# Will this change to a Trainium2 kernel pass its check?

The kernel runs 3 model parts in a row (tinystar, lstm, stablelm) on the 8 cores of one Trainium2 chip. It is written with Tile and Bass and kept as a source tree under src/, which a build step joins into one file. The check builds it, runs it in the instruction-level simulator with the race detector on, and compares the outputs with a reference. The source before the change passes.

## The change

~~~diff
--- a/src/lstm/plan.py
+++ b/src/lstm/plan.py
@@ -12,13 +12,13 @@
         Region("l.c0raw", 128 * 2, "begin", "begin"),
         Region("l.cell", c.SEQS * 4, "begin", "end"),
         Region("l.xown", 2 * c.X_BLOCKS * c.CHUNK * 2, "hand", "hand"),
-        Region("l.x0", x, "t1.up", "early"),
-        Region("l.x1", x, "t1.up", "values"),
-        Region("l.trail", c.KB * c.ROWS * 2, "t1.up", "end"),
+        Region("l.x0", x, "t1.up0", "early"),
+        Region("l.x1", x, "t1.up0", "values"),
+        Region("l.trail", c.KB * c.ROWS * 2, "t1.up0", "end"),
         Region("l.slice", 2 * c.SLOTS * c.CHUNK * 2, "hand", "end"),
         Region("l.mine", 128 * 2, "hand", "early"),
         Region("l.part", 5 * 128 * 2, "values", "end"),
-        Region("l.wos", c.KB * 128 * 2, "t1.down2", "end"),
+        Region("l.wos", c.KB * 128 * 2, "t1.down5", "end"),
         Region("l.bos", 128 * 2, "begin", "end"),
     ]
 
--- a/src/schedule.py
+++ b/src/schedule.py
@@ -15,7 +15,10 @@
 from src.stablelm.layer import StableLm
 from src.tinystar import plan as tinystar_plan
 from src.tinystar.layer import TinyStar
-STAGES = ["begin", "t0.att", "t0.up", "t0.down", "t1.att", "t1.up", "t1.down", "t1.down2", "hand", "early", "qkv", "scores", "values", "end"]
+STAGES = ["begin"]
+for _l in range(2):
+    STAGES += [f"t{_l}.att"] + [f"t{_l}.{_part}{_i}" for _part in ("up", "down") for _i in range(6)]
+STAGES += ["hand", "early", "qkv", "scores", "values", "end"]
 STATE = 7.5
 def regions():
     return consts.regions() + tinystar_plan.regions() + lstm_plan.regions() + stablelm_plan.regions()
@@ -51,10 +54,9 @@
     stream.issue(stable.keys.loads("t1.att"))
     tiny.attend(1)
     env.exchange.open(lstm.shared() + stable.shared() + homes, 16)
-    stream.issue(stable.keys.loads("t1.up"))
-    tiny.mlp(1, meanwhile=lambda: stable.keys.turn(15))
-    stream.issue(stable.keys.loads("t1.down"))
-    stream.issue(stable.keys.loads("t1.down2"))
+    tiny.mlp(1, meanwhile=lambda: stable.keys.turn(12))
+    stream.issue(stable.keys.loads("t1.down0"))
+    stream.issue(stable.w.qkv_loads())
     stream.issue(lstm.weight_slice())
 def steps(env, tiny, lstm, stable, y0, y1, outs):
     nc, rows = env.nc, tiny.result()
@@ -114,10 +116,9 @@
         stable.open()
         env.stream.hold(there)
         env.stream.issue(lstm.x_slice())
-        env.stream.issue(stable.w.qkv_loads())
         env.stream.trickle()
         env.stream.issue(stable.value_loads("hand"))
-        stable.keys.turn(8)
+        stable.keys.turn(10)
         weave.add(0, recurrence())
         weave.run()
         env.stream.pump(1e9)
--- a/src/stablelm/config.py
+++ b/src/stablelm/config.py
@@ -9,6 +9,7 @@
 RES = 4
 PIECES = 16
 PER = SEQS // PIECES
-KEYS_BY = (("t1.att", 6), ("t1.up", 8), ("t1.down", 12), ("t1.down2", 16))
+KEYS_BY = (("t1.att", 6), ("t1.up1", 9), ("t1.up3", 12), ("t1.up5", 15), ("t1.down0", 16))
 VALUES_BY = (("hand", 3), ("scores", 12), ("values", 16))
+WEIGHTS_FROM = ("t1.down1", "t1.down2", "t1.down3", "t1.down4")
 
--- a/src/stablelm/plan.py
+++ b/src/stablelm/plan.py
@@ -8,7 +8,7 @@
         Region("s.stack", 128 * 2, "begin", "begin"),
         Region("s.cols", 32 * 4, "begin", "qkv"),
         Region("s.turn", 2 * c.TURN * 4, "begin", "qkv"),
-        Region("s.x", c.HALF * 2, "t1.up", "end"),
+        Region("s.x", c.HALF * 2, "t1.up0", "end"),
         Region("s.hat", c.HALF * 2, "qkv", "qkv"),
         Region("s.h", c.KB * c.SEQS * 2, "qkv", "qkv"),
         Region("s.qk", 2 * c.SHARD * 4, "qkv", "qkv"),
@@ -26,11 +26,11 @@
         Region("s.half", c.HEADS * c.SEQS * 4, "values", "values"),
         Region("s.odd", c.HEADS * c.SEQS * 4, "values", "values"),
         Region("s.mix", 2 * c.SEQS * 2, "values", "values"),
-        Region("s.all", 16 * c.SEQS * 2, "t1.up", "end"),
-        Region("s.ys", 8 * c.SHARD * 2, "t1.up", "end"),
+        Region("s.all", 16 * c.SEQS * 2, "t1.up0", "end"),
+        Region("s.ys", 8 * c.SHARD * 2, "t1.up0", "end"),
         Region("s.res", c.SHARD * 2, "qkv", "end"),
     ]
-    out += [Region(f"s.wqkv{q}", c.KB // 4 * 3 * c.SHARD * 2, "t1.down", "qkv") for q in range(4)]
+    out += [Region(f"s.wqkv{q}", c.KB // 4 * 3 * c.SHARD * 2, c.WEIGHTS_FROM[q], "qkv") for q in range(4)]
     since = lambda table, i: next(stage for stage, n in table if i < n)
     out += [Region(f"s.k{i}", piece, since(c.KEYS_BY, max(i - 1, 0)), "scores") for i in range(c.PIECES + 1)]
     out += [Region(f"s.v{i}", piece, since(c.VALUES_BY, i), "values") for i in range(c.PIECES)]
--- a/src/tinystar/config.py
+++ b/src/tinystar/config.py
@@ -9,6 +9,7 @@
 HB = HIDDEN // P
 PIECES = 6
 DOWN_BLOCKS = HB // PIECES
+UP_COLS = DOWN_BLOCKS * P
 GROUP = 4
 GROUPS = HEADS // GROUP
 MASK_ROW, PEAK_ROW = 64, 96
--- a/src/tinystar/load.py
+++ b/src/tinystar/load.py
@@ -56,9 +56,9 @@
         yield self.o, [(self.o[:], blocks(w("w_o")), 3)]
     def up_loads(self):
         for i in range(c.PIECES):
-            t = self.env.arena.tile(f"t.wup{self.l}.{i}", [P, c.HIDDEN], BF16)
+            t = self.env.arena.tile(f"t.wup{self.l}.{i}", [P, c.KB, c.UP_COLS], BF16)
             self.up.append(t)
-            yield t, [(t[:], self.source("w_up")[i * P : (i + 1) * P, :], 2)]
+            yield t, [(t[:], blocks(self.source("w_up")[:, i * c.UP_COLS : (i + 1) * c.UP_COLS]), 2)]
     def down_loads(self):
         n = c.DOWN_BLOCKS * P
         for i in range(len(self.down), c.PIECES):
--- a/src/tinystar/mlp.py
+++ b/src/tinystar/mlp.py
@@ -3,12 +3,11 @@
 from src.tinystar import config as c
 BANKS = (2, 3, 4, 5)
 SUMS = ((0, slice(0, 512)), (1, slice(512, c.WIDTH)))
-EARLY = c.PIECES // 2
 class Mlp:
     def __init__(self, env):
         self.env = env
         self.ring = Ring(env, "up")
-        self.half, self.sums, self.added = (env.tc.alloc_semaphore(f"mlp_{n}") for n in ("half", "sums", "added"))
+        self.piece, self.sums, self.added = (env.tc.alloc_semaphore(f"mlp_{n}") for n in ("piece", "sums", "added"))
     def run(self, w, h, hid, x):
         env, nc = self.env, self.env.nc
         banks = [env.arena.bank(b, [P, P], F32, "up") for b in BANKS]
@@ -16,11 +15,14 @@
         with Section(env) as section:
             self.ring.open(section, banks, c.HB)
             self.up(w, h, hid)
-            section.finished(self.ring.full, c.HB, [h, *w.up])
+            for i in range(c.PIECES):
+                section.finished(self.ring.full, (i + 1) * c.DOWN_BLOCKS, [w.up[i]])
+            for i in range(c.PIECES - 1):
+                section.finished(self.piece, i + 1, [w.down[i]])
+            section.finished(self.ring.full, c.HB, [h])
             section.finished(self.ring.free, c.HB, [*banks, *env.biases.cols[1:]])
             self.down(w, hid, accs)
-            section.finished(self.half, 1, w.down[:EARLY])
-            section.finished(self.sums, 2, [hid, *w.down[EARLY:], env.biases.rows, env.consts.ones])
+            section.finished(self.sums, 2, [hid, w.down[-1], env.biases.rows, env.consts.ones])
             for n, (acc, cols) in enumerate(accs):
                 nc.vector.wait_ge(self.sums, n + 1)
                 nc.vector.tensor_add(x[:, cols], x[:, cols], acc[:]).then_inc(self.added, 1)
@@ -28,9 +30,9 @@
     def up(self, w, h, hid):
         nc, bias = self.env.nc, self.env.biases.col("b_up", w.l)
         for n in range(c.HB):
-            acc = self.ring.fill(n)
+            acc, at = self.ring.fill(n), n % c.DOWN_BLOCKS * P
             for k in range(c.KB):
-                last = nc.tensor.matmul(acc[:], lhsT=w.up[k][:, n * P : (n + 1) * P], rhs=h[:, k, :], start=k == 0, stop=k == c.KB - 1)
+                last = nc.tensor.matmul(acc[:], lhsT=w.up[n // c.DOWN_BLOCKS][:, k, at : at + P], rhs=h[:, k, :], start=k == 0, stop=k == c.KB - 1)
             self.ring.filled(last)
             self.ring.take(nc.scalar, n)
             self.ring.taken(nc.scalar.activation(hid[:, n, :], acc[:], ACT.Gelu_apprx_tanh, bias=bias[:, n : n + 1]))
@@ -38,19 +40,13 @@
         nc, (row, ones) = self.env.nc, self.env.biases.row("b_down", w.l)
         for acc, cols in accs:
             nc.tensor.matmul(acc[:], lhsT=ones, rhs=row[:, cols], start=True, stop=False)
-        middle = EARLY * c.DOWN_BLOCKS
-        order = [(b, half) for b in range(middle) for half in range(2)]
-        order += [(b, half) for half in range(2) for b in range(middle, c.HB)]
-        seen = 0
-        for b, half in order:
-            acc, cols = accs[half]
-            if b >= seen:
-                self.ring.wait_taken(nc.tensor, b)
-                seen = b + 1
-            rhs = w.down[b // c.DOWN_BLOCKS][:, b % c.DOWN_BLOCKS, cols]
-            mm = nc.tensor.matmul(acc[:], lhsT=hid[:, b, :], rhs=rhs, start=False, stop=b == c.HB - 1)
-            if (b, half) == (middle - 1, 1):
-                mm.then_inc(self.half, 1)
-            if b == c.HB - 1:
-                mm.then_inc(self.sums, 1)
+        for b in range(c.HB):
+            piece, at = w.down[b // c.DOWN_BLOCKS], b % c.DOWN_BLOCKS
+            self.ring.wait_taken(nc.tensor, b)
+            for acc, cols in accs:
+                mm = nc.tensor.matmul(acc[:], lhsT=hid[:, b, :], rhs=piece[:, at, cols], start=False, stop=b == c.HB - 1)
+                if b == c.HB - 1:
+                    mm.then_inc(self.sums, 1)
+            if at == c.DOWN_BLOCKS - 1 and b < c.HB - 1:
+                mm.then_inc(self.piece, 1)
 
--- a/src/tinystar/plan.py
+++ b/src/tinystar/plan.py
@@ -2,15 +2,15 @@
 from src.tinystar import config as c
 def regions():
     out = [
-        Region("t.x", c.WIDTH * 4, "begin", "t1.down2"),
+        Region("t.x", c.WIDTH * 4, "begin", "hand"),
         Region("t.xin", c.WIDTH * 2, "begin", "t0.att"),
-        Region("t.hat", c.WIDTH * 2, "begin", "t1.up"),
-        Region("t.h", c.WIDTH * 2, "begin", "t1.up"),
+        Region("t.hat", c.WIDTH * 2, "begin", "t1.up5"),
+        Region("t.h", c.WIDTH * 2, "begin", "t1.up5"),
         Region("t.q", c.HEADS * 128 * 2, "begin", "t1.att"),
         Region("t.own", 2 * 128 * 2, "begin", "t1.att"),
         Region("t.v", 10 * 128 * 2, "begin", "t1.att"),
         Region("t.mix", c.WIDTH * 2, "begin", "t1.att"),
-        Region("t.hid", c.HIDDEN * 2, "t0.up", "t1.down2"),
+        Region("t.hid", c.HIDDEN * 2, "t0.up0", "t1.down5"),
         Region("t.which", 16 * 64 * 4, "begin", "begin"),
         Region("t.inv0", 2048, "begin", "t1.att"),
         Region("t.inv1", 2048, "begin", "t1.att"),
@@ -18,25 +18,23 @@
         Region("t.kv", 8 * 128 * 2, "begin", "t1.att"),
         Region("t.raw0", 8 * 256 * 2, "begin", "t0.att"),
         Region("t.raw1", 8 * 256 * 2, "begin", "t1.att"),
-        Region("t.rows", c.LAYERS * c.WIDTH * 2, "begin", "t1.down2"),
-        Region("t.cols0", 128 * 4, "begin", "t1.down2"),
-        Region("t.cols1", 128 * 4, "begin", "t1.down2"),
+        Region("t.rows", c.LAYERS * c.WIDTH * 2, "begin", "t1.down5"),
+        Region("t.cols0", 128 * 4, "begin", "t1.down5"),
+        Region("t.cols1", 128 * 4, "begin", "t1.down5"),
         Region("t.stack0", 128 * 2, "begin", "begin"),
         Region("t.stack1", 128 * 2, "begin", "begin"),
         Region("t.out", c.WIDTH * 2, "hand", "end"),
     ]
     out += [Region(f"t.p{i}", 1024, "begin", "t1.att") for i in range(6)]
     att = [("begin", "t0.att"), ("begin", "t1.att")]
-    up = [("begin", "t0.up"), ("t0.up", "t1.up")]
-    down = [("begin", "t0.down"), ("t0.down", "t1.down2")]
+    up, down = ("begin", "t0.up0"), ("begin", "t0.down0")
     for l in range(c.LAYERS):
         out += [
             Region(f"t.wq{l}", c.KB * c.WIDTH * 2, *att[l]),
             Region(f"t.wkv{l}", c.KB * 2 * c.HEAD * 2, *att[l]),
             Region(f"t.wo{l}", c.KB * c.WIDTH * 2, *att[l]),
         ]
-        out += [Region(f"t.wup{l}.{i}", c.HIDDEN * 2, *up[l]) for i in range(c.PIECES)]
-        last = lambda i: "t1.down" if l and i < c.PIECES // 2 else down[l][1]
-        out += [Region(f"t.wdown{l}.{i}", c.DOWN_BLOCKS * c.WIDTH * 2, down[l][0], last(i)) for i in range(c.PIECES)]
+        out += [Region(f"t.wup{l}.{i}", c.KB * c.UP_COLS * 2, up[l], f"t{l}.up{i}") for i in range(c.PIECES)]
+        out += [Region(f"t.wdown{l}.{i}", c.DOWN_BLOCKS * c.WIDTH * 2, down[l], f"t{l}.down{i}") for i in range(c.PIECES)]
     return out
 
~~~

## Review

The change splits the MLP stages into six up and six down pieces and moves the loads of keys and QKV weights. Which files make up the source tree?

~~~text
$ wc -l src/*
    1 src/NAME
  206 src/build.py
   56 src/common/arena.py
   27 src/common/consts.py
   12 src/common/env.py
   33 src/common/exchange.py
   36 src/common/norm.py
   12 src/common/order.py
   31 src/common/pipeline.py
   51 src/common/stream.py
   10 src/common/types.py
   36 src/common/weave.py
   19 src/lstm/config.py
   51 src/lstm/layer.py
   40 src/lstm/load.py
   31 src/lstm/output.py
   23 src/lstm/plan.py
   46 src/lstm/step.py
   11 src/main.py
  139 src/schedule.py
   91 src/stablelm/attend.py
   13 src/stablelm/config.py
   77 src/stablelm/layer.py
   59 src/stablelm/load.py
   37 src/stablelm/plan.py
   71 src/stablelm/qkv.py
  139 src/tinystar/attend.py
   17 src/tinystar/config.py
   90 src/tinystar/layer.py
   67 src/tinystar/load.py
   40 src/tinystar/masks.py
   55 src/tinystar/mlp.py
   41 src/tinystar/plan.py
   50 src/tinystar/project.py
 1718 total
~~~

The listing shows 34 files, with src/schedule.py and src/common/arena.py likely central. In what order does src/schedule.py open, attend, run the MLP and issue loads?

~~~text
$ cat -n src/schedule.py | sed -n '1,80p'
1	from contextlib import ExitStack
2	from itertools import islice
3	from src.common import consts
4	from src.common.arena import Arena
5	from src.common.env import Env
6	from src.common.exchange import Exchange
7	from src.common.order import by_hand
8	from src.common.stream import Stream
9	from src.common.types import BF16, P
10	from src.common.weave import Wait, Weave
11	from src.lstm import config as lstm_config
12	from src.lstm import plan as lstm_plan
13	from src.lstm.layer import Lstm
14	from src.stablelm import plan as stablelm_plan
15	from src.stablelm.layer import StableLm
16	from src.tinystar import plan as tinystar_plan
17	from src.tinystar.layer import TinyStar
18	STAGES = ["begin", "t0.att", "t0.up", "t0.down", "t1.att", "t1.up", "t1.down", "t1.down2", "hand", "early", "qkv", "scores", "values", "end"]
19	STATE = 7.5
20	def regions():
21	    return consts.regions() + tinystar_plan.regions() + lstm_plan.regions() + stablelm_plan.regions()
22	def run(tc, ins, outs):
23	    with ExitStack() as stack:
24	        env = Env(tc, stack, Arena(tc, stack, regions(), STAGES))
25	        env.consts = consts.Consts(env.arena)
26	        env.stream = Stream(env)
27	        tiny, lstm, stable = TinyStar(env, ins), Lstm(env, ins), StableLm(env, ins)
28	        y0 = tc.nc.dram_tensor("y0_rows", [P, 8, 768], BF16)[:, :, :]
29	        y1 = tc.nc.dram_tensor("y1_parts", [P, 8, 5 * P], BF16)[:, :, :]
30	        env.exchange = Exchange(env)
31	        env.exchange.open(tiny.shared(), 2)
32	        tokens(env, tiny, lstm, stable, ins, [y0, y1])
33	        steps(env, tiny, lstm, stable, y0, y1, outs)
34	        env.exchange.close()
35	def tokens(env, tiny, lstm, stable, ins, homes):
36	    w, stream = tiny.w, env.stream
37	    tiny.begin(ins)
38	    stream.issue(w[0].query_loads())
39	    stream.hold(tiny.project(0))
40	    for loads in (w[0].out_loads, w[0].up_loads, w[0].down_loads, w[1].query_loads, w[1].out_loads):
41	        stream.issue(loads())
42	    tiny.attend(0)
43	    lstm.begin()
44	    stable.begin()
45	    stream.issue(w[1].up_loads())
46	    tiny.mlp(0)
47	    stream.issue(islice(w[1].down_loads(), 3))
48	    tiny.project(1)
49	    stream.issue(w[1].down_loads())
50	    stream.issue(lstm.w.gate_loads())
51	    stream.issue(stable.keys.loads("t1.att"))
52	    tiny.attend(1)
53	    env.exchange.open(lstm.shared() + stable.shared() + homes, 16)
54	    stream.issue(stable.keys.loads("t1.up"))
55	    tiny.mlp(1, meanwhile=lambda: stable.keys.turn(15))
56	    stream.issue(stable.keys.loads("t1.down"))
57	    stream.issue(stable.keys.loads("t1.down2"))
58	    stream.issue(lstm.weight_slice())
59	def steps(env, tiny, lstm, stable, y0, y1, outs):
60	    nc, rows = env.nc, tiny.result()
61	    weave = Weave(env, 7)
62	    part = env.arena.tile("l.part", [P, 5, P], BF16)
63	    def recurrence():
64	        lstm.open_pair(0)
65	        gates = lstm.recur(0)
66	        nc.scalar.preload_act_table_set("exp_and_others")
67	        yield 3.0
68	        yield Wait(6.5)
69	        lstm.drive(steps=1, first=0)
70	        lstm.finish(0, gates)
71	        stable.keys.turn(4)
72	        yield 2.5
73	        lstm.drive(steps=1, first=1)
74	        yield 2.5
75	        yield Wait(3.4)
76	        for i in range(1, lstm_config.STEPS):
77	            lstm.finish(i, lstm.recur(i))
78	            if i < 3:
79	                stable.keys.turn(3)
80	            yield 1.6
~~~

The listing showed src/common/arena.py at 56 lines. How does the arena place regions by first and last stage?

~~~text
$ cat -n src/common/arena.py | sed -n '1,56p'
1	import random
2	from dataclasses import dataclass
3	from src.common.types import BANK_BYTES
4	SBUF_BYTES = 186 * 1024
5	ALIGN = 64
6	TRIES = 20000
7	@dataclass(frozen=True)
8	class Region:
9	    name: str
10	    bytes: int
11	    first: str
12	    last: str
13	def first_fit(order):
14	    placed, where = [], {}
15	    for name, size, first, last in order:
16	        offset = 0
17	        for lo, hi in sorted((o, o + s) for o, s, b, e in placed if b <= last and first <= e):
18	            if offset + size <= lo:
19	                break
20	            offset = max(offset, hi)
21	        placed.append((offset, size, first, last))
22	        where[name] = offset
23	    return where, max(o + s for o, s, _, _ in placed)
24	def layout(regions, stages, limit):
25	    at = {s: n for n, s in enumerate(stages)}
26	    order = [(r.name, -(-r.bytes // ALIGN) * ALIGN, at[r.first], at[r.last]) for r in regions]
27	    assert len({r[0] for r in order}) == len(order), "arena: a region is listed twice"
28	    order.sort(key=lambda r: (-r[3], r[2], -r[1]))
29	    where, high = first_fit(order)
30	    rand = random.Random(0)
31	    for _ in range(TRIES):
32	        if high <= limit:
33	            return where
34	        other = order[:]
35	        other.insert(rand.randrange(len(other)), other.pop(rand.randrange(len(other))))
36	        there, top = first_fit(other)
37	        if top <= high:
38	            order, where, high = other, there, top
39	    raise ValueError(f"arena: the plan needs {high} bytes, {limit} are there")
40	class Arena:
41	    def __init__(self, tc, stack, regions, stages):
42	        self.tc, self.nc = tc, tc.nc
43	        self.regions = {r.name: r for r in regions}
44	        self.where = layout(regions, stages, SBUF_BYTES)
45	        self.sbuf = stack.enter_context(tc.sbuf_pool(name="arena", bufs=1))
46	        self.psum = stack.enter_context(tc.psum_pool(name="banks", bufs=1))
47	    def tile(self, name, shape, dtype):
48	        size = dtype_bytes(dtype)
49	        for n in shape[1:]:
50	            size *= n
51	        assert size <= self.regions[name].bytes, f"{name}: {size} bytes asked, {self.regions[name].bytes} planned"
52	        return self.sbuf.tile(list(shape), dtype, name=name.replace(".", "_"), tag=name, offset=self.where[name])
53	    def bank(self, first, shape, dtype, name="acc"):
54	        return self.psum.tile(list(shape), dtype, name=f"{name}_b{first}", tag=f"bank{first}", offset=first * BANK_BYTES)
55	def dtype_bytes(dtype):
56	    return {"bfloat16": 2, "float32": 4, "int32": 4, "uint32": 4}[str(dtype).split(".")[-1]]
~~~

The listing showed src/common/stream.py at 51 lines. In what order and on which queue does the stream start the loads, and what do hold, trickle and pump do?

~~~text
$ cat -n src/common/stream.py | sed -n '1,51p'
1	import math
2	from src.common.order import SYNC
3	RING, DEPTH = 3, 3
4	class Stream:
5	    def __init__(self, env):
6	        self.env, self.count, self.gate, self.queue = env, 0, None, []
7	        self.full()
8	        self.ring = [[env.tc.alloc_semaphore(f"stream{i}_{j}") for j in range(DEPTH)] for i in range(RING)]
9	    def full(self):
10	        self.width, self.depth, self.finer = RING, DEPTH, 1
11	    def trickle(self):
12	        self.width, self.depth, self.finer = 2, 1, 2
13	    def hold(self, inst):
14	        self.gate = inst
15	    def later(self, loads):
16	        self.queue.append(loads)
17	    def pump(self, megabytes, after=None):
18	        if after is not None:
19	            self.hold(after)
20	        while self.queue and megabytes > 0:
21	            load = next(self.queue[0], None)
22	            if load is None:
23	                self.queue.pop(0)
24	                continue
25	            megabytes -= sum(math.prod(part.shape) for part, _, _ in load[1]) * 2e-6
26	            self.issue([load])
27	    def need(self, tiles, count):
28	        while len(tiles) < count:
29	            assert self.queue, "a load is missing from the queue"
30	            self.pump(0.1)
31	    def issue(self, loads):
32	        for tile, parts, *others in loads:
33	            pieces = [piece for part, source, cuts in parts for piece in cut(part, source, cuts * self.finer)]
34	            sems = self.ring[self.count % self.width][: min(self.depth, len(pieces))]
35	            self.count += 1
36	            done = {(sem, 16 * len(pieces[i :: self.depth])): [tile, *others] for i, sem in enumerate(sems)}
37	            with self.env.tc.tile_critical(done=done):
38	                if self.gate is not None:
39	                    self.env.tc.add_manual_dep(self.env.tc.active_crit_inst, self.gate.ins.name, SYNC, reason="stream hold")
40	                    self.gate = None
41	                for n, (out, source) in enumerate(pieces):
42	                    sem, before = sems[n % self.depth], n // self.depth
43	                    if before:
44	                        self.env.nc.sync.wait_ge(sem, 16 * before)
45	                    self.env.nc.sync.dma_start(out=out, in_=source).then_inc(sem, 16)
46	def cut(part, source, cuts):
47	    cuts = math.gcd(cuts, part.shape[1])
48	    size = part.shape[1] // cuts
49	    return [(part[:, i * size : (i + 1) * size], source[:, i * size : (i + 1) * size]) for i in range(cuts)]
50	def blocks(source):
51	    return source.rearrange("(k p) n -> p k n", p=128)
~~~

The listing showed src/common/pipeline.py at 31 lines, likely the home of Ring and Section. What does section.finished record?

~~~text
$ cat -n src/common/pipeline.py | sed -n '1,31p'
1	class Section:
2	    def __init__(self, env):
3	        self.done = {}
4	        self.guard = env.tc.tile_critical(done=self.done)
5	    def __enter__(self):
6	        self.guard.__enter__()
7	        return self
8	    def __exit__(self, *error):
9	        return self.guard.__exit__(*error)
10	    def finished(self, sem, count, tiles):
11	        self.done.setdefault((sem, count), []).extend(tiles)
12	class Ring:
13	    def __init__(self, env, name):
14	        self.env = env
15	        self.full, self.free = (env.tc.alloc_semaphore(f"{name}_{n}") for n in ("full", "free"))
16	    def open(self, section, banks, count):
17	        self.banks = banks
18	        section.finished(self.full, count, [])
19	        section.finished(self.free, count, [])
20	    def fill(self, n):
21	        if n >= len(self.banks):
22	            self.env.nc.tensor.wait_ge(self.free, n - len(self.banks) + 1)
23	        return self.banks[n % len(self.banks)]
24	    def filled(self, matmul):
25	        matmul.then_inc(self.full, 1)
26	    def take(self, engine, n):
27	        engine.wait_ge(self.full, n + 1)
28	    def taken(self, inst):
29	        inst.then_inc(self.free, 1)
30	    def wait_taken(self, engine, n):
31	        engine.wait_ge(self.free, n + 1)
~~~

The stream lines show that one critical block per tile starts the pieces on the sync engine in issue order. How do keys.loads, keys.turn and qkv_loads build and consume their tiles?

~~~text
$ cat -n src/stablelm/load.py | sed -n '1,59p'
1	from src.common.stream import blocks
2	from src.common.types import BF16, F32, P
3	from src.stablelm import config as c
4	class Weights:
5	    def __init__(self, env, ins):
6	        self.env, self.ins, self.qkv, self.o = env, ins, [], []
7	    def biases(self):
8	        nc, arena, ins = self.env.nc, self.env.arena, self.ins
9	        self.rows = arena.tile("s.rows", [1, 3, c.SHARD], BF16)
10	        for i, n in enumerate("qkv"):
11	            nc.gpsimd.dma_start(out=self.rows[:, i, :], in_=ins[f"stablelm_b_{n}"].rearrange("(n p) -> n p", n=1))
12	        stack = arena.tile("s.stack", [32, P], BF16)
13	        for i, n in enumerate(("g_a", "b_a")):
14	            nc.gpsimd.dma_start(out=stack[16 * i : 16 * i + 16, :], in_=ins["stablelm_" + n].rearrange("(n p) -> n p", p=P))
15	        turned = arena.bank(7, [P, 32], BF16, "cols")
16	        nc.tensor.transpose(turned[:], stack[:], self.env.consts.ident[0:32, 0:32])
17	        self.cols = arena.tile("s.cols", [P, 32], F32)
18	        nc.vector.tensor_copy(self.cols[:], turned[:])
19	        both = self.env.small([1, 2, c.TURN], BF16, "angles")
20	        for i, n in enumerate(("cos", "sin")):
21	            nc.gpsimd.dma_start(out=both[:, i, :], in_=ins["stablelm_" + n])
22	        spread = arena.bank(6, [P, 2, c.TURN], F32, "angles")
23	        nc.tensor.matmul(spread[:], lhsT=self.env.consts.ones[0:1, :], rhs=both[:], start=True, stop=True)
24	        self.turn = arena.tile("s.turn", [P, 2, c.TURN], F32)
25	        nc.vector.tensor_copy(self.turn[:], spread[:])
26	    def qkv_loads(self):
27	        for q in range(4):
28	            t = self.env.arena.tile(f"s.wqkv{q}", [P, c.KB // 4, 3, c.SHARD], BF16)
29	            rows = slice(q * c.WIDTH // 4, (q + 1) * c.WIDTH // 4)
30	            self.qkv.append(t)
31	            yield t, [(t[:, :, i, :], blocks(self.ins[f"stablelm_w_{n}"][rows]), 1) for i, n in enumerate("qkv")]
32	    def out_loads(self):
33	        t = self.env.arena.tile("s.wo", [P, c.KB, c.SHARD], BF16)
34	        self.o.append(t)
35	        yield t, [(t[:], blocks(self.ins["stablelm_w_o"]), 4)]
36	def cache_piece(env, past, name, i):
37	    tile = env.arena.tile(name, [P, c.PER, 256], BF16)
38	    rows = past[i * c.PER : (i + 1) * c.PER].rearrange("b h s e -> b (h s e)").rearrange("b (p f) -> p b f", p=P)
39	    return tile, [(tile[:], rows, 1)]
40	class Keys:
41	    def __init__(self, env, past):
42	        self.env, self.past, self.raw, self.turned, self.units = env, past, [], [], self.work()
43	    def loads(self, stage):
44	        while len(self.raw) < dict(c.KEYS_BY)[stage]:
45	            load = cache_piece(self.env, self.past, f"s.k{len(self.raw) + 1}", len(self.raw))
46	            self.raw.append(load[0])
47	            yield load
48	    def work(self):
49	        for i in range(c.PIECES):
50	            to = self.env.arena.tile(f"s.k{i}", [P, c.PER, 2, c.RES, 32], BF16)
51	            self.turned.append(to)
52	            by_block = self.raw[i][:].rearrange("p b (r two e) -> p b two r e", r=c.RES, two=2)
53	            for b in range(0, c.PER, 4):
54	                for two in range(2):
55	                    self.env.nc.vector.transpose(to[:, b : b + 4, two], by_block[:, b : b + 4, two])
56	                yield
57	    def turn(self, units):
58	        for _ in range(units):
59	            next(self.units, None)
~~~

turn(12) covers key pieces 0 to 5, since work yields twice per piece. The diff moves s.wqkv, s.k7 to s.k16, s.x, s.all and s.ys to new first stages. Which regions of the StableLM plan stand beside them, and until which stage?

~~~text
$ cat -n src/stablelm/plan.py | sed -n '1,37p'
1	from src.common.arena import Region
2	from src.stablelm import config as c
3	def regions():
4	    piece = c.PER * 256 * 2
5	    out = [
6	        Region("s.wo", c.KB * c.SHARD * 2, "values", "end"),
7	        Region("s.rows", 3 * c.SHARD * 2, "begin", "qkv"),
8	        Region("s.stack", 128 * 2, "begin", "begin"),
9	        Region("s.cols", 32 * 4, "begin", "qkv"),
10	        Region("s.turn", 2 * c.TURN * 4, "begin", "qkv"),
11	        Region("s.x", c.HALF * 2, "t1.up", "end"),
12	        Region("s.hat", c.HALF * 2, "qkv", "qkv"),
13	        Region("s.h", c.KB * c.SEQS * 2, "qkv", "qkv"),
14	        Region("s.qk", 2 * c.SHARD * 4, "qkv", "qkv"),
15	        Region("s.prod", c.SHARD * 4, "qkv", "qkv"),
16	        Region("s.by0", 2 * 128 * 4, "qkv", "qkv"),
17	        Region("s.by1", 2 * 128 * 4, "qkv", "qkv"),
18	        Region("s.val", c.SHARD * 4, "qkv", "values"),
19	        Region("s.qperm", c.SHARD * 2, "qkv", "qkv"),
20	        Region("s.qz", c.SEQS * 8 * 2, "hand", "scores"),
21	        Region("s.pz", c.SEQS * 16 * 2, "scores", "values"),
22	        Region("s.sc", c.RES * c.SEQS * 4, "scores", "scores"),
23	        Region("s.e", c.RES * c.SEQS * 4, "scores", "values"),
24	        Region("s.p", c.RES * c.SEQS * 2, "scores", "values"),
25	        Region("s.new", c.SHARD * 4, "values", "values"),
26	        Region("s.half", c.HEADS * c.SEQS * 4, "values", "values"),
27	        Region("s.odd", c.HEADS * c.SEQS * 4, "values", "values"),
28	        Region("s.mix", 2 * c.SEQS * 2, "values", "values"),
29	        Region("s.all", 16 * c.SEQS * 2, "t1.up", "end"),
30	        Region("s.ys", 8 * c.SHARD * 2, "t1.up", "end"),
31	        Region("s.res", c.SHARD * 2, "qkv", "end"),
32	    ]
33	    out += [Region(f"s.wqkv{q}", c.KB // 4 * 3 * c.SHARD * 2, "t1.down", "qkv") for q in range(4)]
34	    since = lambda table, i: next(stage for stage, n in table if i < n)
35	    out += [Region(f"s.k{i}", piece, since(c.KEYS_BY, max(i - 1, 0)), "scores") for i in range(c.PIECES + 1)]
36	    out += [Region(f"s.v{i}", piece, since(c.VALUES_BY, i), "values") for i in range(c.PIECES)]
37	    return out
~~~

Hazards: arena capacity, several counts of up_full and mlp_piece in one section, stream semaphore reuse after the moved loads, Tile slot waits, sync queue order, region lifetimes. Tile_critical takes the done map of a Section. Which pages of the documentation describe critical sections and done counts?

~~~text
$ grep -rnE 'critical|done=' docs
(library or docs, not printed)
~~~

Docs page 02-tile.md, lines 118 to 160, covers sections and done keys. How does done= treat several counts of one semaphore?

~~~text
$ cat -n docs/trainium-docs/programming-models/02-tile.md | sed -n '116,172p'
(library or docs, not printed)
~~~

The schedule calls stable.begin, stable.open and stable.attention, and value_loads feeds the stream. Which tiles do they create, and in what order are loads queued or consumed?

~~~text
$ cat -n src/stablelm/layer.py | sed -n '1,77p'
1	from src.common.types import BF16, F32, P
2	from src.common.weave import Wait
3	from src.stablelm import config as c
4	from src.stablelm import attend, qkv
5	from src.stablelm.load import Keys, Weights, cache_piece
6	class StableLm:
7	    def __init__(self, env, ins):
8	        self.env, self.ins, self.w = env, ins, Weights(env, ins)
9	        self.keys, self.values = Keys(env, ins["stablelm_k_past"]), []
10	    def shared(self):
11	        self.all = self.env.arena.tile("s.all", [P, 8, 2, c.SEQS], BF16)
12	        self.x = self.env.arena.tile("s.x", [P, c.HALF], BF16)
13	        self.ys = self.env.arena.tile("s.ys", [P, 8, c.SHARD], BF16)
14	        return [self.all[:], self.ys[:], self.x[:]]
15	    def begin(self):
16	        self.w.biases()
17	    def open(self):
18	        self.qz = self.env.arena.tile("s.qz", [P, 2, c.HEADS, c.SEQS], BF16)
19	        self.env.nc.gpsimd.memset(self.qz[:], 0.0)
20	    def start(self):
21	        env, nc, w, x = self.env, self.env.nc, self.w, self.x
22	        self.res = env.arena.tile("s.res", [P, c.SHARD], BF16)
23	        nc.scalar.dma_start(out=self.res[:], in_=x[:, env.ds(env.pid % 4 * c.SHARD, c.SHARD)])
24	        hat = qkv.norm_rows(env, x)
25	        yield Wait(5.0)
26	        h = qkv.norm_turned(env, w, hat)
27	        yield 0.5
28	        yield Wait(2.4)
29	        env.stream.need(w.qkv, 4)
30	        qk, self.val = yield from qkv.project(env, w, h)
31	        qkv.rotate(env, w, qk)
32	        perm = qkv.permute_queries(env, qk)
33	        self.snew = qkv.new_scores(env, qk)
34	        env.stream.full()
35	        env.stream.issue(self.value_loads("scores"))
36	        yield Wait(2.4)
37	        qkv.turn_queries(env, perm, self.qz)
38	        yield 0.4
39	        yield Wait(0.7)
40	    def attention(self):
41	        env, nc, w = self.env, self.env.nc, self.w
42	        sc = yield from attend.scores(env, self.qz, self.keys.turned)
43	        pz = env.arena.tile("s.pz", [P, 2, c.HEADS, 2, c.SEQS], BF16)
44	        nc.gpsimd.memset(pz[:], 0.0)
45	        env.stream.issue(self.value_loads("values"))
46	        env.stream.issue(w.out_loads())
47	        yield Wait(0.8)
48	        s = attend.turn_scores(env, sc)
49	        yield 1.1
50	        p, pnew = attend.softmax(env, s, self.snew)
51	        yield Wait(5.0)
52	        attend.turn_weights(env, p, pz)
53	        half = attend.new_values(env, pnew, self.val)
54	        yield 1.6
55	        yield Wait(1.4)
56	        env.stream.need(self.values, c.PIECES)
57	        accs = yield from attend.products(env, self.values, pz)
58	        mix = attend.combine(env, accs, half)
59	        env.exchange.gather(self.all[:].rearrange("p r k b -> p r (k b)"), mix[:].rearrange("p k b -> p (k b)"))
60	        yield Wait(7.5)
61	    def finish(self, out):
62	        env, nc = self.env, self.env.nc
63	        env.stream.need(self.w.o, 1)
64	        acc = env.arena.bank(5, [P, c.SHARD], F32, "y")
65	        for k in range(c.KB):
66	            nc.tensor.matmul(acc[:], lhsT=self.all[:, k // 2, k % 2, :], rhs=self.w.o[0][:, k, :], start=k == 0, stop=k == c.KB - 1)
67	        mine = self.ys[:, 0, :]
68	        nc.vector.tensor_add(mine, acc[:], self.res[:])
69	        yield 2.5
70	        env.exchange.to_first(self.ys[:], mine)
71	        env.exchange.store(out, self.ys[:].rearrange("b r n -> b (r n)"))
72	    def value_loads(self, stage):
73	        while len(self.values) < dict(c.VALUES_BY)[stage]:
74	            i = len(self.values)
75	            load = cache_piece(self.env, self.ins["stablelm_v_past"], f"s.v{i}", i)
76	            self.values.append(load[0])
77	            yield load
~~~

The section page, lines 147 to 157, showed that values count from entry and that several keys are allowed. By hand, first_fit ends at 188096 of 190464 bytes; l.part at 39616 then overlaps s.cols, s.turn and s.prod, although line 62 of src/schedule.py allocates it early. What do pools say of tiles placed at an explicit offset?

~~~text
$ grep -rnE 'offset=|same bytes|overlapping slots|overlapping tiles' docs/trainium-docs/programming-models/02-tile.md
(library or docs, not printed)
~~~

Page line 48 has the first write of a tile with an offset wait for the last use of tiles that were written earlier on its bytes. It names the write, so the early allocation of l.part is likely harmless. In the computed layout s.qperm at 114880 lies under s.v10 from 111296, loaded before turn_queries. Does turn_queries read s.qperm?

~~~text
$ cat -n src/stablelm/qkv.py | sed -n '1,71p'
1	from src.common.norm import gain_bias, normalize, row_stats, turn_rows
2	from src.common.types import ALU, AX, BF16, F32, P
3	from src.stablelm import config as c
4	BANKS = (4, 5)
5	def norm_rows(env, x):
6	    mean, rstd = row_stats(env, x, (slice(0, 512), slice(512, 1024)), c.EPS)
7	    hat = env.arena.tile("s.hat", [P, c.HALF], BF16)
8	    normalize(env, hat, x, mean, rstd, 512)
9	    return hat
10	def norm_turned(env, w, hat):
11	    h = env.arena.tile("s.h", [P, c.KB, P], BF16)
12	    for i, engine in enumerate(("dve", "act")):
13	        turned = env.arena.bank(BANKS[i], [P, 4, P], BF16, "turned")
14	        turn_rows(env.nc, turned, hat, env.consts.ident[:], range(4 * i, 4 * i + 4))
15	        for j in range(8):
16	            k = 4 * i + j % 4 + 8 * (j // 4)
17	            gain_bias(env.nc, engine, h[:, k, :], turned[:, j % 4, :], w.cols[:, k : k + 1], w.cols[:, 16 + k : 17 + k])
18	    return h
19	def project(env, w, h):
20	    nc, arena = env.nc, env.arena
21	    qk = arena.tile("s.qk", [P, 2, c.HEADS, c.HEAD], F32)
22	    val = arena.tile("s.val", [P, c.HEADS, c.HEAD], F32)
23	    for bank, part in zip(BANKS, (slice(0, 2), slice(2, 3))):
24	        n = part.stop - part.start
25	        acc = arena.bank(bank, [P, n, c.SHARD], F32, "qkv")
26	        nc.tensor.matmul(acc[:], lhsT=env.consts.ones[0:1, :], rhs=w.rows[:, part, :], start=True, stop=False)
27	        for k in range(c.KB):
28	            nc.tensor.matmul(acc[:], lhsT=h[:, k, :], rhs=w.qkv[k // 4][:, k % 4, part, :], start=False, stop=k == c.KB - 1)
29	            if k % 4 == 3:
30	                yield 0.55 * n
31	        flat = acc[:].rearrange("b i n -> b (i n)")
32	        if n == 2:
33	            nc.vector.tensor_copy(qk[:].rearrange("b i h e -> b (i h e)"), flat)
34	        else:
35	            nc.scalar.copy(val[:].rearrange("b h e -> b (h e)"), flat)
36	    return qk, val
37	def rotate(env, w, qk):
38	    nc = env.nc
39	    v = qk[:].rearrange("b i h e -> b (i h) e")
40	    pair = v[:, :, 0 : 2 * c.TURN].rearrange("b g (two n) -> b g two n", two=2)
41	    shape = [P, 8, 2, c.TURN]
42	    by = []
43	    for i in range(2):
44	        t = env.arena.tile(f"s.by{i}", shape, F32)
45	        angle = w.turn[:, i, :].unsqueeze(1).unsqueeze(1).broadcast_to(shape)
46	        nc.vector.tensor_tensor(t[:], pair, angle, op=ALU.mult)
47	        by.append(t)
48	    nc.vector.tensor_sub(pair[:, :, 0, :], by[0][:, :, 0, :], by[1][:, :, 1, :])
49	    nc.vector.tensor_add(pair[:, :, 1, :], by[0][:, :, 1, :], by[1][:, :, 0, :])
50	def new_scores(env, qk):
51	    nc = env.nc
52	    prod = env.arena.tile("s.prod", [P, c.HEADS, c.HEAD], F32)
53	    nc.gpsimd.tensor_tensor(prod[:], qk[:, 0], qk[:, 1], op=ALU.mult)
54	    out = env.small([P, c.HEADS], F32, "snew")
55	    nc.vector.tensor_reduce(out[:], prod[:], axis=AX.X, op=ALU.add)
56	    return out
57	def permute_queries(env, qk):
58	    perm = env.arena.tile("s.qperm", [P, 2, c.HEADS, 32], BF16)
59	    env.nc.vector.tensor_copy(perm[:].rearrange("b two h e -> b h two e"), qk[:, 0].rearrange("b h (two e) -> b h two e", two=2))
60	    return perm
61	def turn_queries(env, perm, qz):
62	    nc = env.nc
63	    for two in range(2):
64	        turned = env.arena.bank(BANKS[two], [P, P], BF16, "qt")
65	        nc.tensor.transpose(turned[:], perm[:, two].rearrange("b h e -> b (h e)"), env.consts.ident[:])
66	        for h in range(c.HEADS):
67	            rows = slice(32 * h, 32 * h + 32)
68	            if two:
69	                nc.scalar.copy(qz[rows, two, h], turned[rows])
70	            else:
71	                nc.vector.tensor_copy(qz[rows, two, h], turned[rows])
~~~

turn_queries (src/stablelm/qkv.py line 65) reads s.qperm, which lies under s.v10, after the loads of layer.py line 35. Page line 48 makes such a first write wait for the last use.

## Verdict

1. The change cuts w_up by columns, frees w.up and w.down piece by piece, and issues the QKV loads before steps(). Key loads 6 and 7 move from before tiny.mlp(1) to after it, where loads 8 to 15 already stood.
2. Before, up_full at c.HB freed w.up and mlp_half at 1 freed w.down 0 to 2. Now up_full at 4(i+1) covers the matmuls that read w.up[i]. mlp_piece follows the second accumulator's last matmul of a piece. Values count from section entry, and several keys are allowed, so the counts are true.
3. Keys: turn(12) uses pieces 0 to 5 (two yields each), and six are loaded. turn(10) ends in piece 10 of 16. Later turns of 4, 3 and 3 make 32.
4. Sync queue: w_down loads precede the keys that wait for MLP pieces, so this hazard is closed. The hold still meets x_slice, and four QKV tiles satisfy need.
5. Memory: replaying first_fit by hand gives a top of 188096 bytes against 190464. t.x now lasts to hand, which keeps t.out off its bytes.
6. Largest remaining risk: that layout puts s.qperm under s.v10, loaded before the transpose is traced, and l.part over s.cols and s.prod. Page line 48 makes the first write wait for the last use. The transpose needs no later sync load in the lines read. The weave code and by_hand were not read, so this stays slightly open. It likely holds.

Forecast: passes.

## The check

~~~text
tile_stack_tinystar_lstm_stablelm.py: 32 modules, 1542 lines
Relative error of output 0 in the simulator: 4.519e-03
Relative error of output 1 in the simulator: 4.793e-03
Relative error of output 2 in the simulator: 5.906e-03
1 passed
~~~

## What the pass rests on

The changed kernel passed, with errors from 4.5e-03 to 5.9e-03, so the arena found a layout and the moved loads hold in the check; the run prints no offsets. The value of up_full that frees each piece of w_up carries the new reuse of its bytes. Does a wrong value, 4 for every piece, make the check fail, and by which message?

The line that lists w.up[i] under up_full at (i + 1) * DOWN_BLOCKS tells Tile when the matmuls have finished reading each piece of w_up. The patch lists every piece at 4 instead, which proves the end of piece 0 alone. Later loads on the bytes of pieces 1 to 5, such as w_down pieces of layer 1 or key pieces, then wait too little and can be written while the tensor engine still has to read them. The listed maximum stays 24 through h, so the build should not refuse the count.

~~~diff
--- a/src/tinystar/mlp.py
+++ b/src/tinystar/mlp.py
@@ -16,7 +16,7 @@
             self.ring.open(section, banks, c.HB)
             self.up(w, h, hid)
             for i in range(c.PIECES):
-                section.finished(self.ring.full, (i + 1) * c.DOWN_BLOCKS, [w.up[i]])
+                section.finished(self.ring.full, c.DOWN_BLOCKS, [w.up[i]])
             for i in range(c.PIECES - 1):
                 section.finished(self.piece, i + 1, [w.down[i]])
             section.finished(self.ring.full, c.HB, [h])
~~~

The build should accept the kernel, and the race detector likely reports a data race (RaceCondition) between a DMA write on the sync queue and a matmul read of a w_up piece.

~~~text
tile_stack_tinystar_lstm_stablelm.py: 32 modules, 1542 lines
E   concourse.bass_interp.WorkerRaceCondition: Worker process crashed during simulation: 1 (exit code 1), 2 (exit code 1), 3 (exit code 1), 4 (exit code 1), 5 (exit code 1), 6 (exit code 1), 7 (exit code 1), 8 (exit code 1)
E   Worker 1 raised bass_rust.RaceCondition: Single-core race (core 0)
E   WRITE(t_wdown1_0_1210) without proper synchronization with prior op READ(t_wup0_4_423) which is PE instruction #647, but this WRITE is only synchronized with PE instructions through #574. The current op is SDMA packets on HWDGE queue of SP (qSPDynamicHW) engines 0,1,2,3,4,5,6,7,8,9,10,11,12,13,14,15 (#58 on engine 0).
E   Prior Instruction I-1051 :  PE Matmult wait:S[stream1_0]>=48 out=[dt.float32@up_b2_902_set:[[128, 128], [1, 128]]] in=[dt.bfloat16@t_h_884_set:[[768, 128], [1, 128]], dt.bfloat16@t_wup0_4_423_set:[[3072, 128], [1, 128]]] start_tensor_calc=True stop_tensor_calc=False tile_size=(128, 128) tile_position=(0, 0)  layer=timed_kernel
E   Current Instruction I-1213 :  SP DMACopy wait:S[stream0_0]>=128 out=[dt.bfloat16@t_wdown1_0_1210_set:[[3072, 128], [768, 2], [1, 768]]] in=[dt.bfloat16@tinystar_w_down_set+2359296:[[768, 128], [98304, 2], [1, 768]]] queue=qSPDynamicHW mode=Copy oob_is_err=True cce_op=AluOpType.bypass single_packet=False ant_dge_precooked=True  update:S[stream0_0]+=16 layer=timed_kernel
E   Prior READ AP: PhysicalAccessPattern(ap=[[3072, 128], [1, 128]], offset=0, dtype=dt.bfloat16, dynamic_ap_info=None, memref='t_wup0_4_423', memsetref='t_wup0_4_423_set', shape_register=None, bass_ap=None)
E   Current WRITE AP: PhysicalAccessPattern(ap=[[3072, 128], [768, 2], [1, 768]], offset=0, dtype=dt.bfloat16, dynamic_ap_info=None, memref='t_wdown1_0_1210', memsetref='t_wdown1_0_1210_set', shape_register=None, bass_ap=None)
E   Shadow view of prior READ:687
E   Shadow view of current WRITE:829
E   Prior Instruction Traceback:
E     File "test_sim_stack_tinystar_lstm_stablelm.py", line 1161, in test_tile_stack_tinystar_lstm_stablelm
E       _rtest()
E     File "test_sim_stack_tinystar_lstm_stablelm.py", line 867, in test_tile_stack_tinystar_lstm_stablelm
E       _ret = tile_stack_tinystar_lstm_stablelm_kernel(tc, ins, outs)
E     File "src/main.py:11, in tile_stack_tinystar_lstm_stablelm_kernel
E       schedule__run(tc, {n: whole(t) for n, t in ins.items()}, [whole(t) for t in outs])
E     File "src/schedule.py:35, in schedule__run
E       schedule__tokens(env, tiny, lstm, stable, ins, [y0, y1])
E     File "src/schedule.py:49, in schedule__tokens
E       tiny.mlp(0)
E     File "src/tinystar/layer.py:85, in mlp
E       self.pipe.run(w, h, hid, self.x)
E     File "src/tinystar/mlp.py:17, in run
E       self.up(w, h, hid)
E     File "src/tinystar/mlp.py:35, in up
E       last = nc.tensor.matmul(acc[:], lhsT=w.up[n // tinystar_config__DOWN_BLOCKS][:, k, at : at + common_types__P], rhs=h[:, k, :], start=k == 0, stop=k == tinystar_config__KB - 1)
E   Current Instruction Traceback:
E     File "test_sim_stack_tinystar_lstm_stablelm.py", line 1161, in test_tile_stack_tinystar_lstm_stablelm
E       _rtest()
E     File "test_sim_stack_tinystar_lstm_stablelm.py", line 867, in test_tile_stack_tinystar_lstm_stablelm
E       _ret = tile_stack_tinystar_lstm_stablelm_kernel(tc, ins, outs)
E     File "src/main.py:11, in tile_stack_tinystar_lstm_stablelm_kernel
E       schedule__run(tc, {n: whole(t) for n, t in ins.items()}, [whole(t) for t in outs])
E     File "src/schedule.py:35, in schedule__run
E       schedule__tokens(env, tiny, lstm, stable, ins, [y0, y1])
E     File "src/schedule.py:50, in schedule__tokens
E       stream.issue(schedule__islice(w[1].down_loads(), 3))
E     File "src/common/stream.py:45, in issue
E       self.env.nc.sync.dma_start(out=out, in_=source).then_inc(sem, 16)
E   caused by RuntimeError: in instruction I-1213: OpDebugInfo(OpDebugInfoData { op_name: None, tensorizer_id: None, filename: Some("tile_stack_tinystar_lstm_stablelm.py"), lineno: Some(176), bass_funcname: Some("common_stream__Stream.issue"), kernel_name: Some("test_tile_stack_tinystar_lstm_stablelm:timed_kernel"), 
E   (The other workers' errors are in this exception's `raised`, and on stderr.)
1 failed
~~~

## Why

In src/tinystar/mlp.py the changed kernel lists each tile w.up[i] under the semaphore up_full at (i + 1) * DOWN_BLOCKS, and the matmuls of hidden blocks 4i to 4i + 3 read that tile. It passed. With every piece listed at 4, the simulator raised RaceCondition: the sync queue's DMA write of t_wdown1_0 was not ordered after a matmul read of t_wup0_4 in the first MLP. That run bears out the mechanism for piece 4; the runs do not isolate the other pieces, the mlp_piece values, the arena layout or the moved loads. To carry away: in the source before the change and in the version that passed, each w_up tile was listed at an up_full value reached only after its last reading matmul, and the run with pieces 1 to 5 listed too low raced on piece 4.

Read before the verdict: src/schedule.py:1-80, src/common/arena.py:1-56, src/common/stream.py:1-51, src/common/pipeline.py:1-31, src/stablelm/load.py:1-59, src/stablelm/plan.py:1-37, docs/trainium-docs/programming-models/02-tile.md:116-172, src/stablelm/layer.py:1-77, src/stablelm/qkv.py:1-71.
